# Will this change to a Trainium2 kernel pass its check?

The kernel runs 3 model parts in a row (stable3, qwenmoe, mobilellm) on the 8 cores of one Trainium2 chip. It is written with Tile and Bass and kept as a source tree under src/, which a build step joins into one file. The check builds it, runs it in the instruction-level simulator with the race detector on, and compares the outputs with a reference. The source before the change passes.

## The change

~~~diff
--- a/src/common/stream.py
+++ b/src/common/stream.py
@@ -16,8 +16,8 @@
         cut = slice(i, min(i + step, total))
         yield 0, rows, lambda t, cut=cut: t[:, cut], lambda ins, cut=cut: source(ins)[:, cut]
 class Stream:
-    def __init__(self, cx, loads):
-        self.cx, self.loads, self.tiles = cx, loads, {}
+    def __init__(self, cx, loads, aside):
+        self.cx, self.loads, self.tiles, self.aside = cx, loads, {}, aside
         self.sems = [cx.tc.alloc_semaphore(f"stream{i}") for i in range(IN_FLIGHT)]
         self.next, self.live, self.head = 0, [], 0
         self.advance()
@@ -31,6 +31,8 @@
             start = self.head if self.head + load.bytes <= RING else 0
             if not self.fits(start, load.bytes):
                 return
+            for small in self.aside.get(self.next, ()):
+                small(self.cx)
             self.live.append((start, start + load.bytes, load.name))
             self.head = start + load.bytes
             self.tiles[load.name] = self.issue(load, start)
--- a/src/mobilellm/plan.py
+++ b/src/mobilellm/plan.py
@@ -11,7 +11,7 @@
     Buf("m.eye2", (64,), BF, "prepare", "m.values"),
     Buf("m.pick", (KV, ROWS), BF, "prepare", "m.newvals", 12),
     Buf("m.qblk", (COUPLES, ROWS), BF, "prepare", "m.scores"),
-    Buf("m.kT", (COUPLES, S + 2), BF, "m.qkv", "m.scores"),
+    Buf("m.kT", (COUPLES, S + 2), BF, "m.keys", "m.scores"),
     Buf("m.own", (J, 12), F32, "m.qkv", "m.oproj"),
     Buf("m.xg", (J, 12), BF, "m.qkv", "m.qkv"),
     Buf("m.sq", (J, 12), BF, "m.qkv", "m.qkv"),
--- a/src/schedule.py
+++ b/src/schedule.py
@@ -31,8 +31,8 @@
     yield from q_plan.gate_up_loads()
     yield from q_plan.down_loads("a", range(4))
     yield from m_plan.qkv_loads()
+    yield from m_plan.key_loads()
     yield from q_plan.down_loads("b", range(4))
-    yield from m_plan.key_loads()
     yield from m_plan.value_loads()
     yield from m_plan.out_loads()
     yield from m_plan.mlp_loads()
@@ -41,14 +41,14 @@
     every = list(loads())
     for load in every:
         load.hold = HOLDS.get(load.name)
-    cx.stream = Stream(cx, every)
+    cx.stream = Stream(cx, every, {8: (q_norm.load, m_prepare.load)})
 def open_exchange(cx):
     cx.exchange = Exchange(cx, cx.stack, ROUTES)
 ROUTES = [*s_plan.ROUTES, *q_plan.ROUTES, *m_plan.ROUTES]
 BUFFERS = [*consts.BUFFERS, *s_plan.BUFFERS, *q_plan.BUFFERS, *m_plan.BUFFERS, *(r.buffer() for r in ROUTES)]
 BANKS = [*consts.BANKS, *s_plan.BANKS, *q_plan.BANKS, *m_plan.BANKS]
 SCHEDULE = (
-    ("setup", tables.log_exp, open_exchange, s_norm.load, q_norm.load, m_prepare.load, consts.setup, start_stream),
+    ("setup", tables.log_exp, open_exchange, s_norm.load, consts.setup, start_stream),
     ("s.norm", partial(warm, count=80), s_norm.norm, tables.silu, consts.identify, s_norm.pick),
     ("s.gateup", s_gateup.gateup, tables.log_exp),
     ("s.down", s_down.down),
@@ -60,11 +60,11 @@
     ("q.gateup", q_gateup.pipeline, tables.log_exp),
     ("q.downa", q_down.down_a),
     ("x2", q_output.share),
+    ("m.keys", m_prepare.start_keys, m_prepare.keys),
     ("q.downb", q_down.down_b),
     ("x2.take", q_output.take, partial(warm, count=2, columns=512, bank="warm7")),
-    ("m.qkv", q_output.send_rest, m_prepare.start_keys, m_qkv.tokens, m_qkv.project),
+    ("m.qkv", q_output.send_rest, m_qkv.tokens, m_qkv.project),
     ("m.rotate", m_qkv.rotate),
-    ("m.keys", m_prepare.keys),
     ("m.scores", m_attend.scores),
     ("m.newvals", m_qkv.new_values),
     ("m.softmax", m_attend.softmax_rows),
~~~

## Review

The change moves key work before q.downb, moves two small loads into the stream, and reorders key_loads. How does src/schedule.py order the stages and the loads, and where are holds set?

~~~text
$ cat -n src/schedule.py | sed -n '1,80p'
1	from contextlib import ExitStack
2	from functools import partial
3	from src.common import consts, tables
4	from src.common.arena import Arena
5	from src.common.exchange import Exchange
6	from src.common.stream import Stream
7	from src.common.warm import warm
8	from src.mobilellm import attend as m_attend
9	from src.mobilellm import mlp as m_mlp
10	from src.mobilellm import oproj as m_oproj
11	from src.mobilellm import output as m_output
12	from src.mobilellm import plan as m_plan
13	from src.mobilellm import prepare as m_prepare
14	from src.mobilellm import qkv as m_qkv
15	from src.qwenmoe import down as q_down
16	from src.qwenmoe import gateup as q_gateup
17	from src.qwenmoe import norm as q_norm
18	from src.qwenmoe import output as q_output
19	from src.qwenmoe import plan as q_plan
20	from src.stable3 import down as s_down
21	from src.stable3 import gateup as s_gateup
22	from src.stable3 import norm as s_norm
23	from src.stable3 import output as s_output
24	from src.stable3 import plan as s_plan
25	class Context:
26	    def __init__(self, tc, ins, outs):
27	        self.tc, self.nc, self.ins, self.outs = tc, tc.nc, ins, outs
28	def loads():
29	    yield from s_plan.gate_up_loads()
30	    yield from s_plan.down_loads()
31	    yield from q_plan.gate_up_loads()
32	    yield from q_plan.down_loads("a", range(4))
33	    yield from m_plan.qkv_loads()
34	    yield from q_plan.down_loads("b", range(4))
35	    yield from m_plan.key_loads()
36	    yield from m_plan.value_loads()
37	    yield from m_plan.out_loads()
38	    yield from m_plan.mlp_loads()
39	HOLDS = {}
40	def start_stream(cx):
41	    every = list(loads())
42	    for load in every:
43	        load.hold = HOLDS.get(load.name)
44	    cx.stream = Stream(cx, every)
45	def open_exchange(cx):
46	    cx.exchange = Exchange(cx, cx.stack, ROUTES)
47	ROUTES = [*s_plan.ROUTES, *q_plan.ROUTES, *m_plan.ROUTES]
48	BUFFERS = [*consts.BUFFERS, *s_plan.BUFFERS, *q_plan.BUFFERS, *m_plan.BUFFERS, *(r.buffer() for r in ROUTES)]
49	BANKS = [*consts.BANKS, *s_plan.BANKS, *q_plan.BANKS, *m_plan.BANKS]
50	SCHEDULE = (
51	    ("setup", tables.log_exp, open_exchange, s_norm.load, q_norm.load, m_prepare.load, consts.setup, start_stream),
52	    ("s.norm", partial(warm, count=80), s_norm.norm, tables.silu, consts.identify, s_norm.pick),
53	    ("s.gateup", s_gateup.gateup, tables.log_exp),
54	    ("s.down", s_down.down),
55	    ("x1.slots", s_output.send),
56	    ("prepare", q_norm.prepare, m_prepare.gains, m_prepare.rope_matrix, m_prepare.picks),
57	    ("x1", s_output.share),
58	    ("q.norm", q_norm.norm, q_gateup.first),
59	    ("q.factors", q_norm.factors, tables.silu),
60	    ("q.gateup", q_gateup.pipeline, tables.log_exp),
61	    ("q.downa", q_down.down_a),
62	    ("x2", q_output.share),
63	    ("q.downb", q_down.down_b),
64	    ("x2.take", q_output.take, partial(warm, count=2, columns=512, bank="warm7")),
65	    ("m.qkv", q_output.send_rest, m_prepare.start_keys, m_qkv.tokens, m_qkv.project),
66	    ("m.rotate", m_qkv.rotate),
67	    ("m.keys", m_prepare.keys),
68	    ("m.scores", m_attend.scores),
69	    ("m.newvals", m_qkv.new_values),
70	    ("m.softmax", m_attend.softmax_rows),
71	    ("m.weights", m_attend.weights),
72	    ("m.values", m_attend.values),
73	    ("m.oproj", m_oproj.oproj),
74	    ("x3", m_oproj.share),
75	    ("y1.sum", q_output.sum_rest),
76	    ("x3.take", m_oproj.take),
77	    ("m.mlp", m_mlp.norm, tables.silu),
78	    ("m.gateup", m_mlp.gateup),
79	    ("m.down", m_output.own, m_mlp.down),
80	    ("m.out", m_output.share),
~~~

The change extends the class in src/common/stream.py. When does the stream issue a load, and what frees ring bytes?

~~~text
$ cat -n src/common/stream.py | sed -n '1,54p'
1	from src.common.arena import RING
2	from src.common.base import BF
3	from src.common.order import after
4	IN_FLIGHT = 7
5	class Load:
6	    def __init__(self, name, shape, pieces):
7	        self.name, self.shape, self.pieces, self.hold = name, tuple(shape), list(pieces), None
8	    @property
9	    def bytes(self):
10	        n = 2
11	        for d in self.shape:
12	            n *= d
13	        return -(-n // 32) * 32
14	def pieces(rows, total, step, source):
15	    for i in range(0, total, step):
16	        cut = slice(i, min(i + step, total))
17	        yield 0, rows, lambda t, cut=cut: t[:, cut], lambda ins, cut=cut: source(ins)[:, cut]
18	class Stream:
19	    def __init__(self, cx, loads):
20	        self.cx, self.loads, self.tiles = cx, loads, {}
21	        self.sems = [cx.tc.alloc_semaphore(f"stream{i}") for i in range(IN_FLIGHT)]
22	        self.next, self.live, self.head = 0, [], 0
23	        self.advance()
24	    def fits(self, start, size):
25	        return all(start + size <= a or b <= start for a, b, _ in self.live)
26	    def advance(self):
27	        while self.next < len(self.loads):
28	            load = self.loads[self.next]
29	            if load.hold and load.hold not in self.cx.exchange.arrivals:
30	                return
31	            start = self.head if self.head + load.bytes <= RING else 0
32	            if not self.fits(start, load.bytes):
33	                return
34	            self.live.append((start, start + load.bytes, load.name))
35	            self.head = start + load.bytes
36	            self.tiles[load.name] = self.issue(load, start)
37	            self.next += 1
38	    def issue(self, load, start):
39	        cx, sem = self.cx, self.sems[self.next % IN_FLIGHT]
40	        tile = cx.arena.ring(load.name, load.shape, BF, start)
41	        with cx.tc.tile_critical(done={(sem, 16 * len(load.pieces)): [tile]}, name=f"load {load.name}") as section:
42	            for lo, hi, view, source in load.pieces:
43	                cx.nc.sync.dma_start(out=view(tile[lo:hi]), in_=source(cx.ins)).then_inc(sem, 16)
44	        if load.hold:
45	            after(cx, section, cx.exchange.arrivals[load.hold], "the exchange has the DMA engines to itself")
46	        return tile
47	    def __getitem__(self, name):
48	        assert name in self.tiles, f"{name} is not loaded yet; live: {[n for _, _, n in self.live]}"
49	        return self.tiles[name]
50	    def retire(self, *names):
51	        for name in names:
52	            del self.tiles[name]
53	        self.live = [x for x in self.live if x[2] not in names]
54	        self.advance()
~~~

advance returns when the ring is full, and the stream lines showed no hold set except through HOLDS, which is empty at line 39 of src/schedule.py. How does src/mobilellm/prepare.py load its small tiles and start and transpose the keys?

~~~text
$ cat -n src/mobilellm/prepare.py | sed -n '1,62p'
1	from src.common.base import ALU
2	from src.mobilellm.config import E, J, KV, S, SCALE, SLOTS
3	def load(cx):
4	    nc, a = cx.nc, cx.arena
5	    cx.m_grows, cx.m_cs = a.sb("m.grows"), a.sb("m.cs")
6	    for i, name in enumerate(("mobilellm_g_a", "mobilellm_g_m")):
7	        nc.sync.dma_start(out=cx.m_grows[J * i : J * (i + 1)], in_=cx.ins[name].rearrange("(j p) -> j p", p=128))
8	    for i, name in enumerate(("mobilellm_cos", "mobilellm_sin")):
9	        nc.sync.dma_start(out=cx.m_cs[:, i], in_=cx.ins[name][0:1, :].to_broadcast([128, 32]))
10	def gains(cx):
11	    bank = cx.arena.ps("m.gT")
12	    cx.nc.tensor.transpose(bank[:], cx.m_grows[:], cx.eye[: 2 * J, : 2 * J])
13	    cx.m_g = cx.arena.sb("m.g")
14	    cx.nc.vector.tensor_copy(cx.m_g[:].rearrange("p i j -> p (i j)"), bank[:])
15	def rope_matrix(cx):
16	    nc = cx.nc
17	    cx.m_rope = cx.arena.sb("m.rope")
18	    roll, cx.m_eye2 = cx.arena.sb("m.roll"), cx.arena.sb("m.eye2")
19	    eye, one, turned = cx.m_eye2[:], roll[:, 0], roll[:, 1]
20	    nc.vector.tensor_tensor(eye, cx.eye[:, :64], cx.eye[:, 64:], ALU.add)
21	    for lo in (0, 32):
22	        to, back = slice(lo, lo + 32), slice(32 - lo, 64 - lo)
23	        nc.vector.tensor_tensor(one[:, to], eye[:, to], cx.m_cs[:, 0], ALU.mult)
24	        nc.vector.tensor_tensor(turned[:, to], eye[:, back], cx.m_cs[:, 1], ALU.mult)
25	        nc.vector.tensor_tensor(one[:, to], one[:, to], turned[:, to], ALU.add if lo else ALU.subtract)
26	    nc.gpsimd.memset(cx.m_rope[:], 0.0)
27	    for which, factor in ((0, SCALE), (1, 1.0)):
28	        for half in range(2):
29	            p = slice(64 * half, 64 * half + 64)
30	            out = cx.m_rope[p, which, half].rearrange("k (d m) -> k d m", d=2)
31	            nc.vector.tensor_scalar(out, one[p].unsqueeze(1).to_broadcast([64, 2, 64]), factor, None, ALU.mult)
32	def picks(cx):
33	    nc = cx.nc
34	    cx.m_pick = cx.arena.sb("m.pick")
35	    nc.gpsimd.memset(cx.m_pick[:], 0.0)
36	    for kv in range(KV):
37	        out = cx.m_pick[:, kv].rearrange("b (c k g) -> b c k g", k=KV, g=3)[:, :, kv]
38	        nc.gpsimd.tensor_copy(out, cx.eye[:12, :12].unsqueeze(2).to_broadcast([12, 12, 3]))
39	    cx.m_qblk, cx.m_qkv = cx.arena.sb("m.qblk"), cx.arena.sb("m.qkv")
40	    nc.gpsimd.memset(cx.m_qblk[:], 0.0)
41	    nc.gpsimd.memset(cx.m_qkv[64:, 6:9], 0.0)
42	    cx.m_mask = cx.arena.sb("m.mask")
43	    nc.gpsimd.memset(cx.m_mask[:], 0.0)
44	    for m in range(4):
45	        block = cx.m_mask[32 * m : 32 * m + 32].rearrange("p (q m g) -> p q m g", m=4, g=3)
46	        nc.gpsimd.memset(block[:, :, m], 1.0)
47	def start_keys(cx):
48	    cx.m_kT = cx.arena.sb("m.kT")
49	    cx.nc.gpsimd.memset(cx.m_kT[64:, 16:], 0.0)
50	def keys(cx):
51	    nc, a = cx.nc, cx.arena
52	    raw = cx.stream["m.keys"]
53	    for u in range(5):
54	        bank, rows = a.ps(f"m.kT{1 + u % 2}"), 128 if u < 4 else 64
55	        for half in range(rows // 64):
56	            for i in range(SLOTS):
57	                out = bank[64 * half : 64 * half + 64, i]
58	                nc.tensor.transpose(out, raw[:, 2 * u + half, E * i : E * (i + 1)], cx.eye[:])
59	        out = cx.m_kT[:rows, 4 * u : 4 * u + 4, :S].rearrange("p m (i q) -> p m i q", i=SLOTS)
60	        copy = nc.scalar.copy if u % 2 else nc.vector.tensor_copy
61	        copy(out, bank[:rows].rearrange("p i (m q) -> p m i q", m=4))
62	    cx.stream.retire("m.keys")
~~~

The schedule calls Arena and the stream places ring tiles by start offset. How large does src/common/arena.py make the ring?

~~~text
$ cat -n src/common/arena.py | sed -n '1,44p'
1	from src.common.base import P
2	RING = 146 * 1024
3	TOTAL = 206 * 1024
4	BANK = 2048
5	def pack(buffers, stages):
6	    at = {s: i for i, s in enumerate(stages)}
7	    placed, where = [], {}
8	    def rest(start, size, lo, hi):
9	        latest = -1
10	        for off, length, first, last in placed:
11	            if off < start + size and start < off + length:
12	                if first <= hi and lo <= last:
13	                    return None
14	                latest = max(latest, last if last < lo else -1)
15	        return latest
16	    for b in sorted(buffers, key=lambda b: (b.dies != stages[-1], at[b.born], -b.bytes, b.name)):
17	        lo, hi = at[b.born], at[b.dies]
18	        starts = sorted({0, *(off + length for off, length, _, _ in placed)})
19	        options = [(rest(s, b.bytes, lo, hi), s) for s in starts if RING + s + b.bytes <= TOTAL]
20	        options = [o for o in options if o[0] is not None]
21	        assert options, f"SBUF plan: no room for {b.name}"
22	        where[b.name] = min(options)[1]
23	        placed.append((where[b.name], b.bytes, lo, hi))
24	    return where
25	class Arena:
26	    def __init__(self, tc, stack, buffers, banks, stages):
27	        self.sbuf = stack.enter_context(tc.sbuf_pool(name="arena", bufs=1))
28	        self.psum = stack.enter_context(tc.psum_pool(name="banks", bufs=1))
29	        self.buffers = {b.name: b for b in buffers}
30	        self.banks = {b.name: b for b in banks}
31	        assert len(self.buffers) == len(buffers) and len(self.banks) == len(banks)
32	        self.where = pack(buffers, stages)
33	        self.made = 0
34	    def tag(self, name):
35	        self.made += 1
36	        return f"{name}_{self.made}".replace(".", "_")
37	    def sb(self, name):
38	        b = self.buffers[name]
39	        return self.sbuf.tile([b.parts, *b.shape], b.dtype, offset=RING + self.where[name], name=self.tag(name))
40	    def ring(self, name, shape, dtype, offset, parts=P):
41	        return self.sbuf.tile([parts, *shape], dtype, offset=offset, name=self.tag(name))
42	    def ps(self, name):
43	        b = self.banks[name]
44	        return self.psum.tile([b.parts, *b.shape], b.dtype, offset=b.bank * BANK, name=self.tag(name))
~~~

The schedule runs x2 before m.keys in its new place, and the load order puts the q gate/up and q.downa loads ahead of the m loads, but q.downb after m.qkv. What are the routes and the loads in src/qwenmoe/plan.py?

~~~text
$ cat -n src/qwenmoe/plan.py | sed -n '1,57p'
1	from src.common.base import BF, CORES, F32, Bank, Buf
2	from src.common.exchange import Route
3	from src.common.stream import Load, pieces
4	from src.qwenmoe.config import A, D, EXPERTS, F, J, NEXT, ROUTED, STARTS, T
5	BUFFERS = [
6	    Buf("q.gates", (ROUTED,), BF, "setup", "prepare", T),
7	    Buf("q.g", (J,), BF, "setup", "q.norm"),
8	    Buf("q.gatesB", (ROUTED, T), F32, "prepare", "q.factors"),
9	    Buf("q.xg", (J, T), BF, "q.norm", "q.gateup"),
10	    Buf("q.sq", (J, T), BF, "q.norm", "q.factors"),
11	    Buf("q.r", (EXPERTS, T), F32, "q.factors", "q.gateup"),
12	    Buf("q.tmp0", (3, T), F32, "q.gateup", "q.gateup"),
13	    Buf("q.tmp1", (3, T), F32, "q.gateup", "q.gateup"),
14	    Buf("q.hid", (EXPERTS, 3, T), BF, "q.norm", "q.downb"),
15	    Buf("q.pick", (12,), BF, "prepare", "x2.take", T),
16	    Buf("x2.part", (CORES, A * 12), BF, "q.downa", "x2"),
17	    Buf("q.part", (J, T), BF, "q.downa", "y1.sum"),
18	    Buf("y1.mine", (J * T,), BF, "y1.sum", "y1.rows", 16),
19	    Buf("q.y", (D,), BF, "y1.rows", "end", T),
20	]
21	ROUTES = [
22	    Route("x2", "scatter", (CORES, A * 12), alone=True),
23	    Route("y1.slots", "scatter rows", (J * T,)),
24	    Route("y1", "gather rows", (J * T,)),
25	]
26	BANKS = [
27	    Bank("q.gatesB", 6, (ROUTED, T)),
28	    *[Bank(f"q.xT{b}", b, (4, T), BF) for b in (4, 5, 6, 7)],
29	    Bank("q.stats", 3, (T,)),
30	    *[Bank(f"q.gu{b}", b, (3, T)) for b in range(3)],
31	    Bank("q.y0", 4, (5, T)),
32	    Bank("q.y1", 5, (4, T)),
33	    Bank("q.y2", 6, (4, T)),
34	    Bank("q.y3", 7, (3, T)),
35	    Bank("x2.sum", 0, (A, 12)),
36	    *[Bank(f"y1.sum{i}", b, (512,), F32, 16) for i, b in enumerate((6, 7, 0))],
37	    Bank("q.out6", 6, (8, 128), BF, T),
38	    Bank("q.out7", 7, (8, 128), BF, T),
39	]
40	PARTS = {"a": (0, NEXT), "b": (NEXT, D)}
41	def gate_up_loads():
42	    for e in range(EXPERTS):
43	        for name in ("gate", "up"):
44	            def source(ins, name=name, e=e):
45	                w = ins[f"qwenmoe_w_{name}"][e] if e < ROUTED else ins[f"qwenmoe_w_s{name[0]}"][:, :]
46	                return w.rearrange("(p j) f -> p j f", j=J)
47	            yield Load(f"q.{name}{e}", (J, F), pieces(128, J, 4, source))
48	def down_loads(part, experts):
49	    lo, hi = PARTS[part]
50	    for e in experts:
51	        def rows(ins, e=e):
52	            w = ins["qwenmoe_w_down"][e] if e < ROUTED else ins["qwenmoe_w_sd"][:, :]
53	            return w[:, lo:hi]
54	        yield Load(f"q.down{part}{e}", (3, hi - lo), [
55	            (0, 128, lambda t: t[:, 0:2], lambda ins, rows=rows: rows(ins)[: STARTS[2]].rearrange("(c p) d -> p c d", p=128)),
56	            (0, 96, lambda t: t[:, 2], lambda ins, rows=rows: rows(ins)[STARTS[2] :]),
57	        ])
~~~

At the end of src/mobilellm/plan.py, what are the sizes of the m loads that the change reorders in the ring?

~~~text
$ cat -n src/mobilellm/plan.py | sed -n '78,95p'
78	    return source
79	def key_loads():
80	    yield Load("m.keys", (GROUPS, SLOTS * E), pieces(128, GROUPS, 3, _cache("k")))
81	def qkv_loads():
82	    yield Load("m.k", (J, KV * E), pieces(128, J, 9, _rows("w_k")))
83	    yield Load("m.v", (J, KV * E), pieces(128, J, 9, _rows("w_v")))
84	    yield Load("m.q", (J, Q), pieces(128, J, 3, _rows("w_q")))
85	def value_loads():
86	    yield Load("m.vals", (GROUPS, SLOTS * E), pieces(128, GROUPS, 3, _cache("v")))
87	def out_loads():
88	    yield Load("m.wo", (5, D), [
89	        *pieces(128, 4, 2, lambda ins: ins["mobilellm_w_o"][0:512, :].rearrange("(c p) d -> p c d", p=128)),
90	        (0, 64, lambda t: t[:, 4], lambda ins: ins["mobilellm_w_o"][512:576, :]),
91	    ])
92	def mlp_loads():
93	    yield Load("m.gate", (J, HID), pieces(128, J, 3, _rows("w_gate")))
94	    yield Load("m.up", (J, HID), pieces(128, J, 3, _rows("w_up")))
95	    yield Load("m.down", (M, D), pieces(128, M, 1, lambda ins: ins["mobilellm_w_down"][:, :].rearrange("(c p) d -> p c d", p=128)))
~~~

The changed stream runs q_norm.load and m_prepare.load just before it issues load index 8, so the loads before it count. How many loads does src/stable3/plan.py yield, and with what sizes?

~~~text
$ cat -n src/stable3/plan.py | sed -n '1,42p'
1	from src.common.base import BF, F32, Bank, Buf
2	from src.common.exchange import Route
3	from src.common.stream import Load, pieces
4	from src.stable3.config import BANKS as COUNT
5	from src.stable3.config import CHUNKS, D, F, FULL, K, REST, STEPS, T
6	BUFFERS = [
7	    Buf("s.x", (D,), BF, "setup", "x1", T),
8	    Buf("s.xn", (D,), BF, "s.norm", "s.norm", T),
9	    Buf("s.stats", (5, 6), F32, "s.norm", "s.norm", T),
10	    Buf("s.moments", (4,), F32, "s.norm", "s.norm", T),
11	    Buf("s.gb", (2, K), BF, "setup", "s.norm"),
12	    Buf("s.gbf", (2, K), F32, "s.norm", "s.norm"),
13	    Buf("s.pick", (12,), BF, "s.norm", "x1", T),
14	    Buf("s.hT", (K, T), BF, "s.norm", "s.gateup"),
15	    Buf("s.tmp", (CHUNKS, T), F32, "s.gateup", "s.gateup"),
16	    Buf("s.hid", (CHUNKS, T), BF, "s.gateup", "s.down"),
17	    Buf("s.part", (D,), BF, "s.down", "x1", T),
18	    Buf("x1.mine", (D,), BF, "x1", "x1", T // 8),
19	]
20	ROUTES = [Route("x1.slots", "scatter rows", (D,), parts=T), Route("x1", "gather rows", (D,), parts=T)]
21	BANKS = [
22	    Bank("s.tr6", 6, (10, T), BF),
23	    Bank("s.tr7", 7, (10, T), BF),
24	    Bank("s.gate0", 0, (4, T)),
25	    Bank("s.gate1", 1, (3, T)),
26	    Bank("s.up0", 2, (4, T)),
27	    Bank("s.up1", 3, (3, T)),
28	    *[Bank(f"s.y{i}", b, (512,), F32, T) for i, b in enumerate((4, 5, 6, 7, 0)[:COUNT])],
29	    *[Bank(f"x1.sum{i}", b, (512,), F32, T // 8) for i, b in enumerate((1, 2, 3, 4, 5)[:COUNT])],
30	]
31	def gate_up_loads():
32	    for lo, hi in zip(STEPS, STEPS[1:]):
33	        for name in ("gate", "up"):
34	            def source(ins, name=name, lo=lo, hi=hi):
35	                return ins[f"stable3_w_{name}"][:, :].rearrange("(p k) f -> p k f", k=K)[:, lo:hi]
36	            yield Load(f"s.{name}{lo}", (hi - lo, F), pieces(128, hi - lo, hi - lo, source))
37	def down_loads():
38	    for c in range(CHUNKS):
39	        rows = 128 if c < FULL else REST
40	        def source(ins, c=c, rows=rows):
41	            return ins["stable3_w_down"][128 * c : 128 * c + rows, :]
42	        yield Load(f"s.down{c}", (D,), pieces(rows, D, D, source))
~~~

The sizes of the loads depend on constants in the config files. What constants does src/mobilellm/config.py set?

~~~text
$ grep -rnE = src/mobilellm/config.py
1:T, D, EPS = 48, 1152, 1e-06
2:J = D // 128
3:B, KV, G, E, S = 12, 3, 3, 64, 192
4:ROWS = B * KV * G
5:GROUPS, SLOTS = 9, 6
6:COUPLES = 20
7:Q = KV * G * E
8:HID = 3072 // 8
9:M = HID // 128
10:SCALE = 0.125
11:ALL, PAIR = ("core_a", "core_b", "hbm"), ("core_a", "core_b")
12:SPEC = {
~~~

The qwenmoe plan uses constants from a second config file. What constants does src/qwenmoe/config.py set?

~~~text
$ grep -rnE = src/qwenmoe/config.py
1:T, D, EPS = 96, 2048, 1e-06
2:J = D // 128
3:ROUTED, F = 3, 704 // 2
4:EXPERTS = ROUTED + 1
5:ROWS = [128, 128, 96]
6:STARTS = [0, 128, 256]
7:NEXT_T, NEXT = 48, 1152
8:A = NEXT // 128
9:B = J - A
10:ALL, PAIR = ("core_a", "core_b", "hbm"), ("core_a", "core_b")
11:SPEC = {
~~~

The stable3 loads come first in the ring and their sizes use a third config file. What constants does src/stable3/config.py set?

~~~text
$ grep -rnE = src/stable3/config.py
1:T, D, EPS = 96, 2560, 1e-06
2:K = D // 128
3:F = 6912 // 8
4:FULL, REST = divmod(F, 128)
5:CHUNKS = FULL + 1
6:ROWS = [128] * FULL + [REST]
7:NEXT = 2048
8:STEPS = list(range(0, K + 1, 2))
9:BANKS = D // 512
10:ALL = ("core_a", "core_b", "hbm")
11:SPEC = {
~~~

start_keys clears a corner of m.kT, and the change runs it after x2. Where do route buffers live, who writes them from other cores, and what guards those writes?

~~~text
$ cat -n src/common/exchange.py | sed -n '1,37p'
1	from src.common.base import BF, CORES, GROUPS, P, Buf
2	from src.common.lines import pump
3	WORDS = {
4	    "scatter": dict(rearrange="R p S f -> S p R f"),
5	    "gather": dict(repeat="R p f -> S p R f"),
6	    "scatter rows": dict(rearrange="R (S p) f -> S (R p) f"),
7	    "gather rows": dict(repeat="R p f -> S (R p) f"),
8	}
9	class Route:
10	    def __init__(self, name, kind, shape, alone=False, parts=P):
11	        self.name, self.kind, self.shape, self.alone, self.parts = name, kind, shape, alone, parts
12	    def buffer(self):
13	        return Buf(self.name, self.shape, BF, "setup", "end", self.parts)
14	class Exchange:
15	    def __init__(self, cx, stack, routes):
16	        self.cx, self.routes = cx, {r.name: (i, r) for i, r in enumerate(routes)}
17	        self.dests, self.arrivals = {r.name: cx.arena.sb(r.name) for r in routes}, {}
18	        self.handle = stack.enter_context(
19	            cx.tc.collective(replica_groups=GROUPS, shared_outs=[d[:] for d in self.dests.values()], sems=len(routes))
20	        )
21	    def send(self, name, source):
22	        i, route = self.routes[name]
23	        dest, sem = self.dests[name], self.handle.sems[i]
24	        n = self.handle.remote_dma_broadcast_einops(dest[:], source, remote_sem=sem, **WORDS[route.kind])
25	        self.arrivals[name] = self.handle.wait_inc(sem, n, acquire=[dest[:]], block_collective=route.alone)
26	        self.cx.stream.advance()
27	        return dest
28	def fold(cx, bank, slots, last=True):
29	    for r in range(CORES):
30	        cx.nc.tensor.matmul(bank, cx.eye[:], slots[:, r], start=r == 0, stop=last and r == CORES - 1, skip_group_check=not last)
31	def fold_rows(cx, name, slots, mine, banks, spans, first=True):
32	    rows = cx.rows_of[banks[0][:].shape[0]]
33	    groups = [
34	        ([(bank[:], rows[:], slots[:, span], first, True)], bank, [[(mine, mine[:, span], bank[:])]])
35	        for bank, span in zip(banks, spans)
36	    ]
37	    pump(cx, name, groups, [slots, rows])
~~~

The stream retires tiles in prepare.keys at line 62, and each retire calls advance. Where does src/qwenmoe/gateup.py retire its tiles, which fixes when the ring frees bytes?

~~~text
$ cat -n src/qwenmoe/gateup.py | sed -n '1,43p'
1	from src.common import glu
2	from src.common.lines import Section
3	from src.qwenmoe.config import EXPERTS, J, ROUTED, ROWS, STARTS
4	SPANS = ((slice(0, 2), ROWS[0]), (slice(2, 3), ROWS[2]))
5	def _product(cx, w, bank):
6	    for j in range(J):
7	        for c, rows in enumerate(ROWS):
8	            last = cx.nc.tensor.matmul(
9	                bank[:rows, c], w[:, j, STARTS[c] : STARTS[c] + rows], cx.q_xg[:, j],
10	                start=j == 0 and c == 0, stop=j == J - 1, skip_group_check=True,
11	            )
12	    return last
13	def first(cx):
14	    a = cx.arena
15	    cx.q_hid, cx.q_gu = a.sb("q.hid"), [a.ps("q.gu0")]
16	    _product(cx, cx.stream["q.gate0"], cx.q_gu[0])
17	def pipeline(cx):
18	    nc, a = cx.nc, cx.arena
19	    banks, tmps = [*cx.q_gu, a.ps("q.gu1"), a.ps("q.gu2")], [a.sb("q.tmp0"), a.sb("q.tmp1")]
20	    weights = {(name, e): cx.stream[f"q.{name}{e}"] for e in range(EXPERTS) for name in ("gate", "up")}
21	    made, read = {0: None}, {}
22	    def view(t):
23	        return lambda span, rows: banks[t % 3][:rows, span]
24	    with Section(cx, "experts") as s:
25	        def product(t):
26	            if t - 3 in read:
27	                s.dve.wait(nc.tensor, read[t - 3])
28	            w = weights["up" if t % 2 else "gate", t // 2]
29	            made[t] = s.pe.mark(_product(cx, w, banks[t % 3]))
30	            s.uses(s.pe, [w])
31	        product(1)
32	        for e in range(EXPERTS):
33	            tmp = tmps[e % 2]
34	            read[2 * e] = glu.shape(cx, s, SPANS, view(2 * e), tmp, cx.q_r[:, ROUTED], made[2 * e])
35	            if e + 1 < EXPERTS:
36	                product(2 * e + 2)
37	            read[2 * e + 1] = glu.finish(cx, s, SPANS, view(2 * e + 1), tmp, cx.q_r[:, e], cx.q_hid[:, e], made[2 * e + 1])
38	            if e + 1 < EXPERTS:
39	                product(2 * e + 3)
40	        s.uses(s.pe, [*banks, cx.q_xg])
41	        s.uses(s.act, tmps)
42	        s.uses(s.dve, [*banks, *tmps, cx.q_r, cx.q_hid])
43	    cx.stream.retire(*(f"q.{name}{e}" for name, e in weights))
~~~

The hazards of the ring and of Pool rest on the lines read; src/common/glu.py was not read. What does the check report for the changed kernel?

## Verdict

1. The change issues q_norm.load and m_prepare.load before load 8, puts m.keys ahead of the four q.downb loads, and runs start_keys and keys between x2 and q.downb.
2. Small loads: start_stream still runs in setup; prepare.py reads its tiles in prepare or later, and Tile orders them.
3. Ring: s.gate/up plus s.down take 104960 bytes. Up to m.q the head reaches 101248; m.keys (6912) ends at 108160 over q.gate0, so it waits for the retire at gateup.py line 43. All later loads then fit, so the key lookup succeeds.
4. Pool: start_keys likely waits behind the x2 wait, but peers send x2 before their keys, so no cycle. This weighs most and comes out safe.

Forecast: passes.

## The check

~~~text
tile_stack_stable3_qwenmoe_mobilellm.py: 37 modules, 1189 lines
Relative error of output 0 in the simulator: 3.004e-03
Relative error of output 1 in the simulator: 4.558e-03
Relative error of output 2 in the simulator: 5.968e-03
1 passed
~~~

## What the pass rests on

The check printed 1 passed, with relative errors of 3.004e-03, 4.558e-03 and 5.968e-03. In the arena plan the lifetime of q.hid may keep m.kT off its bytes until down_b. Which lines of 02-tile.md treat tile slots, releases and manual order?

~~~text
$ grep -rnE '[Mm]anual schedule|manual_schedule|last use|tile slot|released|release_inst' docs/trainium-docs/programming-models/02-tile.md
(library or docs, not printed)
~~~

The list of users of q.hid decides whether down_b is its last reader after m.keys. Which lines of src/ name q_hid or q.hid?

~~~text
$ grep -rnE 'q_hid|q\.hid' src
src/qwenmoe/down.py:10:        w, x = weights[e][: ROWS[c], c], cx.q_hid[: ROWS[c], e, c]
src/qwenmoe/down.py:20:    pump(cx, f"expert down {part}", groups, [*weights, cx.q_hid])
src/qwenmoe/gateup.py:15:    cx.q_hid, cx.q_gu = a.sb("q.hid"), [a.ps("q.gu0")]
src/qwenmoe/gateup.py:37:            read[2 * e + 1] = glu.finish(cx, s, SPANS, view(2 * e + 1), tmp, cx.q_r[:, e], cx.q_hid[:, e], made[2 * e + 1])
src/qwenmoe/gateup.py:42:        s.uses(s.dve, [*banks, *tmps, cx.q_r, cx.q_hid])
src/qwenmoe/plan.py:14:    Buf("q.hid", (EXPERTS, 3, T), BF, "q.norm", "q.downb"),
~~~

The grep showed q_hid read in src/qwenmoe/down.py, lines 10 and 20, under a name that carries the part, so down_b is likely its last user. By 02-tile.md, the first write to a tile placed with offset= has to wait until earlier-written tiles on those bytes are no longer used (line 48), and inside a manual_schedule region every listed engine, or all engines if none are listed, keeps to the written order (line 184). Declaring q.hid dead at q.gateup tests the buffer choice. Does the build then refuse the kernel, or does it still pass?

The lifetime of q.hid to q.downb keeps m.kT, now born at m.keys, off its bytes while down_b still reads them. With q.hid declared dead at q.gateup, the rule in arena.py should place m.kT at 28032 to 35808, over q.hid at 35040 to 37344. The memset and key copies should then wait for the last read of q.hid in down_b, while the PE transposes of m.keys precede down_b and likely wait for those copies: a cycle that Tile's scheduler should refuse.

~~~diff
--- a/src/qwenmoe/plan.py
+++ b/src/qwenmoe/plan.py
@@ -11,7 +11,7 @@
     Buf("q.r", (EXPERTS, T), F32, "q.factors", "q.gateup"),
     Buf("q.tmp0", (3, T), F32, "q.gateup", "q.gateup"),
     Buf("q.tmp1", (3, T), F32, "q.gateup", "q.gateup"),
-    Buf("q.hid", (EXPERTS, 3, T), BF, "q.norm", "q.downb"),
+    Buf("q.hid", (EXPERTS, 3, T), BF, "q.norm", "q.gateup"),
     Buf("q.pick", (12,), BF, "prepare", "x2.take", T),
     Buf("x2.part", (CORES, A * 12), BF, "q.downa", "x2"),
     Buf("q.part", (J, T), BF, "q.downa", "y1.sum"),
~~~

A deadlock at the build is likely: Tile's scheduler should report a wait for a tile slot or release of q.hid before m.kT can start, with the start_keys memset or the key copies stuck, and the eight cores should not run.

~~~text
tile_stack_stable3_qwenmoe_mobilellm.py: 37 modules, 1189 lines
E   concourse.bass_interp.DeadlockException: Deadlock detected!
E   Tile m_kT_133_1710 (needed by I-1725, InstTensorCopy from src/mobilellm/prepare.py:61) is waiting for a slot of tag 'offset=177536 bytes=7776 bufs=1 align_bytes=32' of pool 'arena' (bufs=1); live tiles on the bytes of that tag's free slots: q_hid_111_1035.
E   Tile m_kT1_136_1740 (needed by I-1741, InstMatmult from src/mobilellm/prepare.py:58) is waiting for a slot of tag 'offset=2048 bytes=2048 bufs=1 align_bytes=32' of pool 'banks' (bufs=1); all of that tag's slots are held by m_kT1_134_1712.
E   If the tiles on a line above must be live at the same time, raise bufs= for their tag or give some of them another tag.
E   If tiles on the same bytes must be live at the same time, give one of them other bytes, for example with offset= or a larger ring window.
Core 0 deadlocked waiting for tile slot m_kT_133_1710 (space=SB, bytes=995328, tag=Some("offset=177536 bytes=7776 bufs=1 align_bytes=32_arena_95")) in I-1725
Core 0 deadlocked waiting for tile slot m_kT1_136_1740 (space=PSUM, bytes=262144, tag=Some("offset=2048 bytes=2048 bufs=1 align_bytes=32_banks_98")) in I-1741
Core 0 deadlocked waiting for tile slot m_kT_133_1710 (space=SB, bytes=995328, tag=Some("offset=177536 bytes=7776 bufs=1 align_bytes=32_arena_95")) in I-1739
Core 0 deadlocked waiting for tile slot m_kT_133_1710 (space=SB, bytes=995328, tag=Some("offset=177536 bytes=7776 bufs=1 align_bytes=32_arena_95")) in I-1711
(cores stuck: [0]; every core's waits and its program are in check.log)
1 failed
~~~

## Why

The change moves the birth of m.kT to m.keys, and src/qwenmoe/plan.py keeps q.hid until q.downb, a later stage, so pack in src/common/arena.py cannot give m.kT bytes of q.hid. With q.hid declared dead at q.gateup, the build deadlocked: m.kT, at offset 177536 (RING, 149504, plus 28032), waited on live q_hid at the copy of src/mobilellm/prepare.py line 61, and a transpose of line 58 waited for the m.kT1 slot. That run bears out this buffer choice; the runs do not isolate the ring order, the stream semaphores, the later small loads or the Pool order.

The kernels whose plan kept q.hid until q.downb passed, before and after the move of m.keys; the one that ended it at q.gateup, with m.keys ahead of q.downb, deadlocked at the build.

Read before the verdict: src/schedule.py:1-80, src/common/stream.py:1-54, src/mobilellm/prepare.py:1-62, src/common/arena.py:1-44, src/qwenmoe/plan.py:1-57, src/mobilellm/plan.py:78-95, src/stable3/plan.py:1-42, src/common/exchange.py:1-37, src/qwenmoe/gateup.py:1-43.
